# Will this change to a Trainium2 kernel pass its check?

The kernel runs 3 model parts in a row (falcon, hunyuan, whisper) on the 8 cores of one Trainium2 chip. It is written with Tile and Bass and kept as a source tree under src/, which a build step joins into one file. The check builds it, runs it in the instruction-level simulator with the race detector on, and compares the outputs with a reference. The source before the change passes.

## The change

~~~diff
--- a/src/common/handover.py
+++ b/src/common/handover.py
@@ -25,7 +25,7 @@
             n = min(width, self.cols - c0)
             if n > 0:
                 src = rows[64 * h:64 * h + SHARE * n_tiles, :n]
-                tokens_to_all(self.batch, self.x[c][:, :, c0:c0 + n], src)
+                tokens_to_all(self.batch, self.x[c][:, :, c0:c0 + n], src, counted=True)
                 self.sent.append(slice(c0, c0 + n))
                 self.layer.nc.vector.tensor_copy(self.own[at:at + SHARE * n_tiles, c0:c0 + n], src)
     def finish(self, c):
--- a/src/common/norms.py
+++ b/src/common/norms.py
@@ -29,14 +29,14 @@
     for bank, on_act, ks in groups:
         for i, k in enumerate(ks):
             scale_shift(L.nc, out(k), bank[:, i, :], scale(k), shift(k), on_act)
-def rms_heads(L, z, out, squares, sums, engine=None, meanwhile=None):
+def head_roots(L, z, squares, sums):
     nc, (rows, heads, width) = L.nc, z.shape
     sums = sums.next()[0:rows, 0:heads]
     for i in range(heads):
         nc.scalar.activation(squares.next()[0:rows, :], z[:, i, :], ACT.Square, accum_out=sums[:, i:i + 1])
     rsqrt(nc, sums, sums, L.eps, 1.0 / width)
-    if meanwhile is not None:
-        meanwhile()
-    (engine or nc.gpsimd).tensor_tensor(out, z, repeated(sums, width), ALU.mult)
+    return sums
+def scale_heads(engine, out, z, roots):
+    engine.tensor_tensor(out, z, repeated(roots, z.shape[2]), ALU.mult)
     return out
 
--- a/src/common/ownership.py
+++ b/src/common/ownership.py
@@ -8,6 +8,6 @@
     send(L, out, in_, alone, rearrange="R (S j) t f -> S (t j) R f", sizes={"j": SHARE, "t": in_.shape[1]})
 def tokens_to_columns(L, out, in_):
     send(L, out, in_, rearrange="R (t j) (S n) -> S (R j) t n", sizes={"j": SHARE, "n": out.shape[2]})
-def tokens_to_all(batch, out, in_):
-    batch.send(out, in_, repeat="R (t a) f -> S (R a) t f", sizes={"t": out.shape[1]})
+def tokens_to_all(batch, out, in_, counted=False):
+    batch.send(out, in_, counted, repeat="R (t a) f -> S (R a) t f", sizes={"t": out.shape[1]})
 
--- a/src/falcon/mlp.py
+++ b/src/falcon/mlp.py
@@ -100,16 +100,15 @@
     end = len(blocks) - 1
     batch_ends = (2, end) if last else (end,)
     L.hand_over.reserve(c, len(batch_ends))
-    L.exchange.open([b.parts for b in blocks] + [b.rows for b in blocks], 2 * len(blocks), counted=True)
+    L.exchange.open([b.parts for b in blocks] + [b.rows for b in blocks], len(blocks) + len(store_after), counted=True)
     def pass_on(n):
-        rows, cols = blocks[n].rows, blocks[n].cols
-        slot = lambda r: rows[:, r, cols]
-        L.hand_over.send(c, slot(0), blocks[n].lo, blocks[n].width)
+        L.hand_over.send(c, blocks[n].rows[:, 0, blocks[n].cols], blocks[n].lo, blocks[n].width)
         if n in batch_ends:
             L.hand_over.finish(c)
-        stored = store_after.get(n)
-        store = (lambda: store_rows(L, stored[0], c, stored[1])) if stored else None
-        to_rank_0(L, slot, slot(0), [rows[:, 1:, cols]], store, in_place=True)
+    def collect(n):
+        rows, lo = store_after[n]
+        slot = lambda r: rows[:, r, :]
+        to_rank_0(L, slot, slot(0), [rows[:, 1:, :]], lambda: store_rows(L, rows, c, lo), in_place=True)
     def compute(n):
         send_partials(L, blocks[n], down_block(L, blocks[n]))
     def finish(n, on_pe=False):
@@ -118,8 +117,9 @@
         guest, enter = L.fill.emit, L.arena.enter
         run_steps(
             (compute, 0), (guest,), (compute, 1), (guest,), (finish, 0), (pass_on, 0), (compute, 2), (guest,), (finish, 1),
-            (compute, 3), (pass_on, 1), (guest,), (compute, 4), (enter, "f_end"),
+            (pass_on, 1), (compute, 3), (guest,), (compute, 4), (enter, "f_end"),
             (guest,), (finish, 2, True), (pass_on, 2), (guest,), (finish, 3, True), (pass_on, 3), (finish, 4, True), (pass_on, 4),
+            (collect, 1), (collect, 2), (collect, 4),
         )
         L.fill.drain()
     else:
@@ -128,6 +128,9 @@
             finish(n)
             if n:
                 pass_on(n - 1)
+            if n - 1 in store_after:
+                collect(n - 1)
         pass_on(end)
+        collect(end)
     L.exchange.close()
 
--- a/src/hunyuan/cross.py
+++ b/src/hunyuan/cross.py
@@ -2,7 +2,7 @@
 from src.common.elementwise import add, mul, repeated
 from src.common.exchange import send
 from src.common.matmul import accumulate, contract, turn, turn_blocks
-from src.common.norms import rms_heads, rsqrt
+from src.common.norms import head_roots, rsqrt, scale_heads
 from src.common.ordering import scoped
 from src.common.softmax import divide_by_sum, negated_max
 from src.common.types import ACT, BF16, F32
@@ -23,7 +23,8 @@
     contract(nc, bank[:], [(L.memT[:, k, 128 * i:128 * i + 128], L.wckv[:, :, k, :]) for k in range(8)])
     add(nc, z[:], bank[:].rearrange("p a (h e) -> p (a h) e", e=E), L.bckv[:].rearrange("p (a e) -> p a e", e=E))
     nc.gpsimd.tensor_copy(L.vc[:, i, :, 0:E], z[:, 2:4, :])
-    L.kn[i] = rms_heads(L, z[:, 0:2, :], L.zn.next()[:, 0:2, :], L.squares, L.square_sums)
+    roots = head_roots(L, z[:, 0:2, :], L.squares, L.square_sums)
+    L.kn[i] = scale_heads(nc.gpsimd, L.zn.next()[:, 0:2, :], z[:, 0:2, :], roots)
 @scoped
 def text_gain(L):
     nc = L.nc
--- a/src/hunyuan/layer.py
+++ b/src/hunyuan/layer.py
@@ -27,7 +27,7 @@
     L.m01, L.part01, L.mod01 = L.keep("m01", [128, 8, 22]), L.keep("part01", [128, 22]), L.keep("mod01", [128, 22])
     L.m2, L.part2 = L.keep("m2", [128, 8, 11]), L.keep("part2", [128, 11])
     L.exchange.reserve([L.m01])
-    first_section(L)
+    first_section(L, behind=x.tile(0)[:, 0:1])
     alloc_qkv_phase(L)
     alloc_heads(L)
     for unit in (begin_mod01, mod01, first_rows, finish_mod01, first_tiles, more_tiles):
@@ -75,10 +75,10 @@
     nc.gpsimd.memset(L.vc[:, :, :, E:E + 1], 1.0)
     nc.gpsimd.memset(L.kc[64:128, :, :], 0.0)
     run_steps(
-        (qkv_norm, L, 0), (qkv_matmul, L, 1), (qk_turn, L, 0), (qkv_norm, L, 1), (qkv_matmul, L, 2), (ln_moments, L, 1, 0, 3),
-        (qk_turn, L, 1), (qkv_norm, L, 2), (qkv_matmul, L, 3), (qk_turn, L, 2), (ln_moments, L, 1, 3), (ln_roots, L, 1),
-        (ln_apply, L, 4), (ln_apply, L, 5), (qkv_norm, L, 3), (mod2, L), (turn_tiles, L, 4, 5), (qkv_matmul, L, 4), (qk_turn, L, 3),
-        (qkv_norm, L, 4), (qkv_matmul, L, 5), (qkv_norm, L, 5), (early_max, L, 1), (qk_turn, L, 4), (qk_turn, L, 5),
+        (qkv_norm, L, 0), (qkv_matmul, L, 1), (qkv_norm, L, 1), (qk_turn, L, 0), (qkv_matmul, L, 2), (qkv_norm, L, 2), (qk_turn, L, 1),
+        (ln_moments, L, 1, 0, 3), (qkv_matmul, L, 3), (qkv_norm, L, 3), (qk_turn, L, 2), (ln_moments, L, 1, 3), (ln_roots, L, 1),
+        (early_max, L, 0), (ln_apply, L, 4), (ln_apply, L, 5), (mod2, L), (qk_turn, L, 3), (turn_tiles, L, 4, 5), (qkv_matmul, L, 4),
+        (qkv_norm, L, 4), (qkv_matmul, L, 5), (qkv_norm, L, 5), (qk_turn, L, 4), (early_max, L, 1), (qk_turn, L, 5),
     )
     self_attention(L, lambda: keep_warm(L, 3, "pv"), lambda: text_turn(L))
 def output(L):
--- a/src/hunyuan/plan.py
+++ b/src/hunyuan/plan.py
@@ -48,13 +48,13 @@
 def head_vectors(L):
     L.head_rows = Rows(L.heads, L.keep("head_rows", [20, E], BF16), tuple(HEAD_COLUMNS), E)
     return [L.head_rows.load(L.ins)]
-def first_section(L):
+def first_section(L, behind):
     L.wm01, m01 = w_mod(L, 0, 2 * D, "w_mod01", pieces=2)
     L.wm2, m2 = w_mod(L, 2 * D, D, "w_mod2")
     w_q, w_k, w_v = w_qkv(L)
     L.stream.section("hunyuan_first", [
-        cond_row(L), [w_q, w_v], m01, [*mod01_bias(L), *head_vectors(L)], m2, [w_k, *qkv_bias(L)],
-    ])
+        cond_row(L), m01, [w_q, w_v], [*mod01_bias(L), *head_vectors(L)], m2, [w_k, *qkv_bias(L)],
+    ], behind=behind)
 def text_section(L):
     L.stream.section("hunyuan_text", [text(L), late_vectors(L)])
 def load_o(L):
--- a/src/hunyuan/qkv.py
+++ b/src/hunyuan/qkv.py
@@ -1,17 +1,16 @@
 from src.common.arena import BankRing, Ring, Shelf
 from src.common.elementwise import add
 from src.common.matmul import accumulate, contract, turn_blocks
-from src.common.norms import normalise, rms_heads, rsqrt, scale_groups, turn_groups
+from src.common.norms import head_roots, normalise, rsqrt, scale_groups, scale_heads, turn_groups
 from src.common.ordering import scoped
 from src.common.types import ACT, BF16, F32, P
-from src.hunyuan.attn import early_max
 from src.hunyuan.config import D, E, KT, NT, SL, T
 GROUPS = (
     (range(0, 4), [(D // 4 * i, D // 4 * (i + 1)) for i in range(4)]),
     (range(4, 6), [(0, 512), (1024, D), (512, 768), (768, 1024)]),
 )
 def alloc_qkv_phase(L):
-    L.xn, L.acc, L.qn = {}, {}, {}
+    L.xn, L.acc, L.qk_z, L.qk_roots = {}, {}, {}, {}
     L.ln_stats = [L.keep("ln_stats", [P, len(tts), 27]) for tts, _ in GROUPS]
     L.st = {tt: stats[:, i, :] for stats, (tts, _) in zip(L.ln_stats, GROUPS) for i, tt in enumerate(tts)}
     L.xh = Ring(L, "xh", [P, D], BF16, 4)
@@ -68,16 +67,17 @@
         contract(nc, v[:], [(h, L.wqkv[2][:, k, :])], opens=k == 0, closes=k == KT - 1)
 @scoped
 def qkv_norm(L, tt):
-    nc, (qk, v), z = L.nc, L.acc[tt], L.z.next()
+    nc, (qk, v) = L.nc, L.acc[tt]
+    z = L.qk_z[tt] = L.z.next()
     by_head = lambda ap: ap.rearrange("p (a e) -> p a e", e=E)
     add(nc, z[:], qk[:].rearrange("p a (h e) -> p (a h) e", e=E), by_head(L.bqkv[:, 0:2 * SL]))
     add(nc, L.V[:, tt, :, 0:E], by_head(v[:]), by_head(L.bqkv[:, 2 * SL:3 * SL]))
-    last = {"engine": nc.vector, "meanwhile": lambda: early_max(L, 0)} if tt == NT - 1 else {}
-    L.qn[tt] = rms_heads(L, z[:], L.zn.next()[:], L.squares, L.square_sums, **last)
+    L.qk_roots[tt] = head_roots(L, z[:], L.squares, L.square_sums)
 @scoped
 def qk_turn(L, tt):
-    nc, bank = L.nc, L.turn_banks.next()
-    turn_blocks(L, bank[0:E], [L.qn[tt][:, i, :] for i in range(4)])
+    nc, bank, zn = L.nc, L.turn_banks.next(), L.zn.next()
+    scale_heads(nc.vector, zn[:], L.qk_z[tt][:], L.qk_roots[tt])
+    turn_blocks(L, bank[0:E], [zn[:, i, :] for i in range(4)])
     cols = slice(P * tt, P * tt + P)
     nc.scalar.copy(L.qT[0:E, :, cols], bank[0:E, 0:2, :])
     nc.scalar.activation(L.kT[0:E, :, cols], bank[0:E, 2:4, :], ACT.Copy, scale=L.gk[:, 0:1])
~~~

## Review

The change touches the hand-over batch, the falcon down projection, the query-key normalisation and the order of the first Hunyuan section. This reading of src/falcon/mlp.py asks what a block of the down projection holds and sends before the change.

~~~text
$ cat -n src/falcon/mlp.py | sed -n '1,80p'
1	from src.common.arena import Ring
2	from src.common.elementwise import gelu
3	from src.common.exchange import Batch, to_rank_0
4	from src.common.mlp import finish_sums
5	from src.common.ordering import run_steps
6	from src.common.ownership import SHARE
7	from src.common.pipeline import Step
8	from src.common.types import BF16, F32, KB, N_CORES, P
9	from src.falcon.config import CHUNKS, CT, CTOK, FT, HB, KT
10	from src.falcon.weave import TO_VEC
11	def up_chunk(L, c):
12	    nc, w = L.nc, L.w
13	    L.hid[c] = hid = alloc_hid(L, c)
14	    for f0 in range(0, FT, 2):
15	        tag = "s" if f0 % 4 else "acc"
16	        yield L.h2_here[c][0]
17	        yield lambda: w.bank_free(tag, 2)
18	        banks = [w.take_bank(tag) for _ in range(2)]
19	        ps = [L.psum("up_ps", [P, CTOK], F32, b) for b in banks]
20	        for g in range(4):
21	            yield L.h2_here[c][g]
22	            h = L.h2[c][g][:].rearrange("p r (k t) -> p k r t", k=4)
23	            for b in range(2):
24	                f = f0 + b
25	                for kk in range(4):
26	                    k = 4 * g + kk
27	                    weights = L.w_up[f // 4][:, k, (f % 4) * P:(f % 4 + 1) * P]
28	                    nc.tensor.matmul(ps[b][:], weights, h[:, kk], start=(k == 0), stop=(k == KT - 1))
29	                t_ps = w.pe(4 * CTOK)
30	                if b == 0:
31	                    yield
32	        for b in range(2):
33	            f = f0 + b
34	            gelu(nc, hid[f][:], ps[b][:], L.cols("b_up", f))
35	            w.release_bank(tag, banks[b], w.act(580, t_ps + TO_VEC))
36	def alloc_hid(L, c):
37	    return Ring(L, "hid", [P, CTOK], BF16, FT, f"hid_{c}").all()
38	def up_section(L, c):
39	    L.hid[c] = hid = alloc_hid(L, c)
40	    h = lambda k: L.h2[c][k // 4][:].rearrange("p r (k t) -> p k r t", k=4)[:, k % 4]
41	    w = lambda f, k: L.w_up[f // 4][:, k, (f % 4) * P:(f % 4 + 1) * P]
42	    steps = []
43	    for f in range(FT):
44	        bank = L.mlp_banks[f % len(L.mlp_banks)]
45	        empty = lambda f=f, bank=bank: gelu(L.nc, hid[f][:], bank[:], L.cols("b_up", f))
46	        frees = L.w_up[f // 4].tiles() if f % 4 == 3 else ()
47	        steps.append(Step(bank, bank[:], [(w(f, k), h(k)) for k in range(KT)], empty, [hid[f]], frees))
48	    L.pipelines.run("up", steps, L.h2[c], [L.cols.tile])
49	class Block:
50	    def __init__(self, L, c, lo, width, slot, rows, rows_lo):
51	        self.c, self.lo, self.width, self.slot = c, lo, width, slot
52	        self.at = 2 * N_CORES * lo
53	        self.parts = L.sb("parts", [P, N_CORES, width], BF16, "parts", self.at)
54	        self.rows, self.cols = rows, slice(rows_lo, rows_lo + width)
55	def down_block(L, block):
56	    width, hid = block.width, L.hid[block.c]
57	    stage = L.sb("stage", [P, 2, CT, width], BF16, "stage", block.at)
58	    tokens = lambda f, i: hid[f][:].rearrange("p (r i) -> p i r", i=CT)[:, i, :]
59	    cols = lambda f: L.w_down[:, f, :].rearrange("p (h n) -> p h n", h=2)[:, :, block.lo:block.lo + width]
60	    steps = []
61	    for i, bank in enumerate(L.mlp_banks):
62	        ps = bank[:, :2 * width].rearrange("p (h n) -> p h n", h=2)
63	        empty = lambda i=i, ps=ps: L.nc.scalar.copy(stage[:, :, i, :], ps)
64	        steps.append(Step(bank, ps, [(tokens(f, i), cols(f)) for f in range(FT)], empty, [stage] if i == CT - 1 else []))
65	    L.pipelines.run("down", steps, [*hid, *L.w_down.tiles()])
66	    return stage
67	def send_partials(L, block, stage):
68	    batch = Batch(L)
69	    for h in range(2):
70	        batch.send(block.parts[64 * h:64 * h + 64], stage[:, h], counted=True, rearrange="R (S a) i f -> S (a i) R f")
71	    batch.wait([block.parts[:]])
72	def finish_block(L, block, on_pe=False):
73	    width, parts, out = block.width, block.parts, block.rows[:, 0, block.cols]
74	    residual = L.x2[block.c][:].rearrange("p n f -> p (n f)")[:, block.lo:block.lo + width]
75	    if on_pe:
76	        how = {"bank": L.bank("sum", [P, width], F32, block.slot % 2)[:]}
77	    else:
78	        how = {"scratch": L.sb("sum4", [P, 4, width], F32, "sum4", 4 * KB * (block.slot % 2))[:]}
79	    L.exchange.beside_signals(finish_sums(L, out, parts, residual, **how))
80	def store_rows(L, rows, c, lo):
~~~

The last lines showed Block, send_partials and finish_block, but not which blocks exist or what store_after holds. This reading of the rest of src/falcon/mlp.py asks how store_after, rows and the exchange count are set up.

~~~text
$ cat -n src/falcon/mlp.py | sed -n '80,140p'
80	def store_rows(L, rows, c, lo):
81	    out = L.out[c * CTOK:(c + 1) * CTOK, :].rearrange("(t r a) (h n) -> h t a r n", t=CT, r=N_CORES, h=2)
82	    for h in range(2):
83	        for t in range(CT):
84	            p0 = 64 * h + SHARE * t
85	            L.nc.sync.dma_start(out=out[h, t, :, :, lo:lo + rows.shape[2]], in_=rows[p0:p0 + SHARE])
86	def blocks_of(L, c):
87	    stores = [(HB, HB), (HB,), (HB // 2, HB // 2)] if c == CHUNKS - 1 else [(HB, HB), (HB, HB)]
88	    blocks, store_after, lo = [], {}, 0
89	    for widths in stores:
90	        store_lo = lo
91	        rows = L.sb("rows", [P, N_CORES, sum(widths)], BF16, "rows", 2 * N_CORES * lo)
92	        for width in widths:
93	            blocks.append(Block(L, c, lo, width, len(blocks), rows, lo - store_lo))
94	            lo += width
95	        store_after[len(blocks) - 1] = (rows, store_lo)
96	    return blocks, store_after
97	def down_chunk(L, c):
98	    last = c == CHUNKS - 1
99	    blocks, store_after = blocks_of(L, c)
100	    end = len(blocks) - 1
101	    batch_ends = (2, end) if last else (end,)
102	    L.hand_over.reserve(c, len(batch_ends))
103	    L.exchange.open([b.parts for b in blocks] + [b.rows for b in blocks], 2 * len(blocks), counted=True)
104	    def pass_on(n):
105	        rows, cols = blocks[n].rows, blocks[n].cols
106	        slot = lambda r: rows[:, r, cols]
107	        L.hand_over.send(c, slot(0), blocks[n].lo, blocks[n].width)
108	        if n in batch_ends:
109	            L.hand_over.finish(c)
110	        stored = store_after.get(n)
111	        store = (lambda: store_rows(L, stored[0], c, stored[1])) if stored else None
112	        to_rank_0(L, slot, slot(0), [rows[:, 1:, cols]], store, in_place=True)
113	    def compute(n):
114	        send_partials(L, blocks[n], down_block(L, blocks[n]))
115	    def finish(n, on_pe=False):
116	        finish_block(L, blocks[n], on_pe)
117	    if last:
118	        guest, enter = L.fill.emit, L.arena.enter
119	        run_steps(
120	            (compute, 0), (guest,), (compute, 1), (guest,), (finish, 0), (pass_on, 0), (compute, 2), (guest,), (finish, 1),
121	            (compute, 3), (pass_on, 1), (guest,), (compute, 4), (enter, "f_end"),
122	            (guest,), (finish, 2, True), (pass_on, 2), (guest,), (finish, 3, True), (pass_on, 3), (finish, 4, True), (pass_on, 4),
123	        )
124	        L.fill.drain()
125	    else:
126	        for n in range(end + 1):
127	            compute(n)
128	            finish(n)
129	            if n:
130	                pass_on(n - 1)
131	        pass_on(end)
132	    L.exchange.close()
~~~

Batch and to_rank_0 come from src/common/exchange.py, and the lines of blocks_of showed three stores for the last chunk and two for another. This reading asks how counted sends, the opened count and in_place work.

~~~text
$ cat -n src/common/exchange.py | sed -n '1,80p'
1	from concourse import bass
2	from concourse.libnrt import TRN2_NUM_CORES_PER_NODE, PhysicalAddress, get_dma_mask_from_physical, logical_to_physical_core_id
3	from src.common.types import CHIP, ENG, N_CORES
4	class Exchange:
5	    def __init__(self, tc):
6	        self.tc, self.nc, self.block, self.cc, self.reserved = tc, tc.nc, None, None, []
7	    def reserve(self, buffers, sends=1):
8	        self.reserved.append((buffers, sends))
9	    def open(self, buffers, sends, counted=False):
10	        self.close()
11	        for more, n in self.reserved:
12	            buffers, sends = [*buffers, *more], sends + n
13	        self.reserved.clear()
14	        shared = list({b.tensor.name: b[:] for b in buffers}.values())
15	        self.block = self.tc.collective(replica_groups=CHIP, shared_outs=shared, sems=sends + counted)
16	        self.cc = self.block.__enter__()
17	        self.count_sem = self.cc.sems[-1] if counted else None
18	        self.left, self.counted, self.sources = list(self.cc.sems[:sends]), 0, []
19	    def close(self):
20	        if self.block is not None:
21	            assert not self.left, f"{len(self.left)} sends of the block were not made"
22	            if self.sources:
23	                self.cc.wait_inc(self.count_sem, self.counted, acquire_for_writing=self.sources, block_collective=True)
24	            self.block.__exit__(None, None, None)
25	            self.block = None
26	    def take_sem(self):
27	        return self.left.pop(0)
28	    def beside_signals(self, inst):
29	        for signal in self.cc.barrier_signals:
30	            self.tc.declare_no_dep(inst.ins, signal, reason="a part that this core alone writes")
31	class Batch:
32	    def __init__(self, L):
33	        self.exchange, self.sem, self.inc = L.exchange, L.exchange.take_sem(), 0
34	    def send(self, out, in_, counted=False, **pattern):
35	        x = self.exchange
36	        how = {"local_sem": x.count_sem} if counted else {}
37	        self.inc += x.cc.remote_dma_broadcast_einops(out, in_, remote_sem=self.sem, **how, **pattern)
38	        if counted:
39	            x.counted += x.nc.gpsimd.remote_dma_broadcast_local_sem_inc
40	            x.sources.append(in_)
41	    def wait(self, buffers, alone=False):
42	        self.exchange.cc.wait_inc(self.sem, self.inc, acquire=buffers, block_collective=alone)
43	def send(L, out, in_, alone=False, **pattern):
44	    batch = Batch(L)
45	    batch.send(out, in_, **pattern)
46	    batch.wait([out], alone)
47	def gather(L, out, in_):
48	    send(L, out, in_, repeat="R p f -> S p R f")
49	def scatter(L, out, in_, alone=False):
50	    send(L, out, in_, alone, rearrange="R p S f -> S p R f")
51	ARMS = 2 * TRN2_NUM_CORES_PER_NODE
52	def rank_of(arm):
53	    return arm.logical % N_CORES
54	def core_at(arm, rank):
55	    logical = (arm.logical - rank_of(arm) + rank) % TRN2_NUM_CORES_PER_NODE
56	    return PhysicalAddress.from_phys(logical_to_physical_core_id(logical, arm.node_id_4, trn_type="TRN2"))
57	def engines_to(source, target):
58	    return get_dma_mask_from_physical(source.phys, target.phys)
59	def to_rank_0(L, slot, in_, acquire, store=None, in_place=False):
60	    x, sem, arrive = L.exchange, L.exchange.take_sem(), {}
61	    for arm in x.tc.SwitchCoreId([ENG.Pool, ENG.SP] if store else [ENG.Pool], n=ARMS):
62	        rank, root = rank_of(arm), core_at(arm, 0)
63	        masks = {r: engines_to(core_at(arm, r), root) for r in range(in_place, N_CORES)}
64	        arrive.setdefault(rank, sum(m.bit_count() for m in masks.values()))
65	        assert arrive[rank] == sum(m.bit_count() for m in masks.values())
66	        if rank in masks:
67	            trigger = x.cc.remote_dma(
68	                slot(rank), in_, remote_sem=sem, pid=root.pnc, routing_id=root.rid, dma_engine_mask=masks[rank]
69	            )
70	            if in_place:
71	                x.beside_signals(trigger)
72	        if rank == 0:
73	            x.cc.wait_inc(sem, arrive[rank], acquire=acquire)
74	            if store:
75	                store()
76	def to_partner(L, moves, acquire):
77	    x, sem, share = L.exchange, L.exchange.take_sem(), 16 // len(moves)
78	    for arm in x.tc.SwitchCoreId([ENG.Pool], n=ARMS):
79	        peer = core_at(arm, rank_of(arm) ^ 1)
80	        assert engines_to(arm.pa, peer) == 0xFFFF, "the cores of a pair reach each other over every engine"
~~~

A counted send adds its in_ to sources, and Exchange.close waits on count_sem with these as acquire_for_writing; to_rank_0 in place leaves rank 0 out and only rank 0 waits. With the change each send of `RowsHandOver` needs count_sem of a counted exchange. This search of src asks who uses the hand-over and which exchanges are opened as counted.

~~~text
$ grep -rnE 'hand_over|RowsHandOver|tokens_to_all|exchange\.open|exchange\.close|exchange\.reserve|counted' src
src/hunyuan/layer.py:29:    L.exchange.reserve([L.m01])
src/hunyuan/layer.py:69:    L.exchange.open([L.m2, L.Kall, L.Vall, *L.mixg], 5)
src/hunyuan/layer.py:116:    L.exchange.open([L.m345, *L.cAll, L.rall, L.x2tok], 6)
src/hunyuan/layer.py:149:    L.exchange.open([*L.recv, *L.outg.values()], 2 * NT - 1)
src/whisper/layer.py:54:    L.exchange.open(receive_buffers(L, Shelf(L, "rec")), 10)
src/whisper/layer.py:72:    L.exchange.close()
src/schedule.py:1:from src.common.handover import ColumnsHandOver, RowsHandOver
src/schedule.py:8:    x1 = RowsHandOver(H, ("x_lo", "x_hi"), (4, 2), 1408, "x_own")
src/common/handover.py:2:from src.common.ownership import SHARE, tokens_to_all
src/common/handover.py:4:class RowsHandOver:
src/common/handover.py:18:        self.layer.exchange.reserve([self.x[c]], batches)
src/common/handover.py:28:                tokens_to_all(self.batch, self.x[c][:, :, c0:c0 + n], src)
src/common/handover.py:39:        self.layer.exchange.reserve([self.buffer])
src/common/ownership.py:11:def tokens_to_all(batch, out, in_):
src/common/exchange.py:9:    def open(self, buffers, sends, counted=False):
src/common/exchange.py:15:        self.block = self.tc.collective(replica_groups=CHIP, shared_outs=shared, sems=sends + counted)
src/common/exchange.py:17:        self.count_sem = self.cc.sems[-1] if counted else None
src/common/exchange.py:18:        self.left, self.counted, self.sources = list(self.cc.sems[:sends]), 0, []
src/common/exchange.py:23:                self.cc.wait_inc(self.count_sem, self.counted, acquire_for_writing=self.sources, block_collective=True)
src/common/exchange.py:34:    def send(self, out, in_, counted=False, **pattern):
src/common/exchange.py:36:        how = {"local_sem": x.count_sem} if counted else {}
src/common/exchange.py:38:        if counted:
src/common/exchange.py:39:            x.counted += x.nc.gpsimd.remote_dma_broadcast_local_sem_inc
src/falcon/traffic.py:13:    L.exchange.open([L.recv[0]], 1)
src/falcon/traffic.py:15:    L.exchange.open(L.h2[0], 4)
src/falcon/traffic.py:17:    L.exchange.open([L.recv[1]], 1)
src/falcon/traffic.py:21:    L.exchange.open(L.h2[1], 4)
src/falcon/layer.py:63:def start(L, hand_over):
src/falcon/layer.py:64:    nc, L.hand_over = L.nc, hand_over
src/falcon/layer.py:83:    L.exchange.open(L.hag, LN_SHARES)
src/falcon/mlp.py:70:        batch.send(block.parts[64 * h:64 * h + 64], stage[:, h], counted=True, rearrange="R (S a) i f -> S (a i) R f")
src/falcon/mlp.py:102:    L.hand_over.reserve(c, len(batch_ends))
src/falcon/mlp.py:103:    L.exchange.open([b.parts for b in blocks] + [b.rows for b in blocks], 2 * len(blocks), counted=True)
src/falcon/mlp.py:107:        L.hand_over.send(c, slot(0), blocks[n].lo, blocks[n].width)
src/falcon/mlp.py:109:            L.hand_over.finish(c)
src/falcon/mlp.py:132:    L.exchange.close()
~~~

The search showed down_chunk to be the one counted exchange and RowsHandOver to be made in src/schedule.py with chunks 4 and 2; in the last chunk the collects now come after the arena enters f_end. This search asks where the regions rows, stage, parts, x_lo, x_hi, x_own and f_end are placed.

~~~text
$ grep -rnE 'f_end|"rows"|"stage"|"parts"|x_hi|x_lo|x_own|"sum4"|"zn"|"z"' src
src/hunyuan/mlp.py:36:        tp = L.bank("rows", [128, 8, 128], BF16, i)
src/hunyuan/qkv.py:18:    L.z = Ring(L, "z", [P, 4, E], F32, 3)
src/hunyuan/qkv.py:19:    L.zn = Ring(L, "zn", [P, 4, E], BF16, 4)
src/whisper/layer.py:9:from src.whisper.layernorm import ln_gathered, ln_input, take_x_own
src/whisper/layer.py:47:    take_x_own(L)
src/whisper/plan.py:9:    shelf = Shelf(L, "rows")
src/whisper/self_attn.py:77:    contract(nc, yps[:, 0:COLS], [(L.ident[0:T, :], L.x_own[:])], opens=False, closes=False)
src/whisper/layernorm.py:43:def take_x_own(L):
src/whisper/layernorm.py:44:    L.x_own = L.const.tile("x_own", [T, COLS], BF16)
src/whisper/layernorm.py:45:    own_columns(L, L.x_own[:], L.x)
src/schedule.py:8:    x1 = RowsHandOver(H, ("x_lo", "x_hi"), (4, 2), 1408, "x_own")
src/common/handover.py:17:            self.own = self.layer.sb("x_own", [SHARE * sum(self.chunks), self.cols], BF16, self.own_region)
src/common/memory_map.py:4:    "f_ln", "f_att0", "f_att1", "f_up0", "f_down0", "f_up1", "f_down1", "f_end",
src/common/memory_map.py:21:    "ln": (196.5, 2, "f_ln", "f_ln"), "keep": (198.5, 7.5, "f_ln", "f_end"),
src/common/memory_map.py:22:    "x2_0": (116.5, 4, "f_att1", "f_down0"), "x2_1": (120.5, 4, "f_att1", "f_end"),
src/common/memory_map.py:28:    "stage": (76.5, 16, "f_down0", "f_end"), "parts": (94.5, 16, "f_down0", "f_end"),
src/common/memory_map.py:29:    "rows": (148.5, 16, "f_down0", "f_end"), "sum4": (168.5, 8, "f_down0", "f_end"),
src/common/memory_map.py:32:    "x_lo": (176.5, 11, "f_down0", "h_qkv"), "x_hi": (52.5, 5.5, "f_down1", "h_qkv"), "x_own": (124.5, 2.75, "f_down0", "h_out"),
src/common/memory_map.py:36:    "xh": (0, 11, "f_down1", "h_qkv"), "hT": (16, 16.5, "f_end", "h_qkv"),
src/common/memory_map.py:37:    "zn": (36, 2.75, "f_end", "h_out"), "z": (43.5, 4.125, "f_end", "h_out"), "text": (127.25, 13.5, "h_qkv", "h_out"),
src/common/memory_map.py:53:    "x": (162.75, 2.75, "h_up", "w_self"), "rows": (165.5, 4, "h_up", "w_mlp"),
src/common/memory_map.py:78:        "up": (0, 1, 2, 3, 4, 5), "rows": (6, 7), "down": ((0, 1, 2), (3, 4, 5)), "sum": (0,),
src/falcon/mlp.py:53:        self.parts = L.sb("parts", [P, N_CORES, width], BF16, "parts", self.at)
src/falcon/mlp.py:57:    stage = L.sb("stage", [P, 2, CT, width], BF16, "stage", block.at)
src/falcon/mlp.py:78:        how = {"scratch": L.sb("sum4", [P, 4, width], F32, "sum4", 4 * KB * (block.slot % 2))[:]}
src/falcon/mlp.py:91:        rows = L.sb("rows", [P, N_CORES, sum(widths)], BF16, "rows", 2 * N_CORES * lo)
src/falcon/mlp.py:121:            (compute, 3), (pass_on, 1), (guest,), (compute, 4), (enter, "f_end"),
~~~

Region rows spans f_down0 to f_end at 148.5 KB for 16 KB, so the phase f_end still covers it, and the ring z has 3 slots and zn 4. This reading of src/hunyuan/qkv.py asks how large the square_sums ring is and who takes from z, zn and the banks.

~~~text
$ cat -n src/hunyuan/qkv.py | sed -n '1,80p'
1	from src.common.arena import BankRing, Ring, Shelf
2	from src.common.elementwise import add
3	from src.common.matmul import accumulate, contract, turn_blocks
4	from src.common.norms import normalise, rms_heads, rsqrt, scale_groups, turn_groups
5	from src.common.ordering import scoped
6	from src.common.types import ACT, BF16, F32, P
7	from src.hunyuan.attn import early_max
8	from src.hunyuan.config import D, E, KT, NT, SL, T
9	GROUPS = (
10	    (range(0, 4), [(D // 4 * i, D // 4 * (i + 1)) for i in range(4)]),
11	    (range(4, 6), [(0, 512), (1024, D), (512, 768), (768, 1024)]),
12	)
13	def alloc_qkv_phase(L):
14	    L.xn, L.acc, L.qn = {}, {}, {}
15	    L.ln_stats = [L.keep("ln_stats", [P, len(tts), 27]) for tts, _ in GROUPS]
16	    L.st = {tt: stats[:, i, :] for stats, (tts, _) in zip(L.ln_stats, GROUPS) for i, tt in enumerate(tts)}
17	    L.xh = Ring(L, "xh", [P, D], BF16, 4)
18	    L.z = Ring(L, "z", [P, 4, E], F32, 3)
19	    L.zn = Ring(L, "zn", [P, 4, E], BF16, 4)
20	    L.squares = L.kept.ring("squares", [P, E], BF16, 2)
21	    L.square_sums = L.kept.ring("square_sums", [P, 4], F32, 4)
22	    L.ln_banks = BankRing(L, "ln", [P, 1024], BF16)
23	    L.qk_banks = BankRing(L, "qk", [P, 2, SL], F32)
24	    L.v_banks = BankRing(L, "v", [P, SL], F32)
25	    L.turn_banks = BankRing(L, "turn", [P, 4, P], BF16)
26	def alloc_heads(L):
27	    nc, heads = L.nc, Shelf(L, "heads")
28	    L.qT, L.kT = heads.tile("qT", [P, 2, T], BF16), heads.tile("kT", [P, 2, T], BF16)
29	    L.V = heads.tile("V", [P, NT, 2, E + 1], BF16)
30	    nc.gpsimd.memset(L.qT[64:128, :, :], 0.0)
31	    nc.gpsimd.memset(L.kT[64:128, :, :], 0.0)
32	    nc.gpsimd.memset(L.kT[96:97, :, :], 1.0)
33	    nc.gpsimd.memset(L.V[:, :, :, E:E + 1], 1.0)
34	@scoped
35	def ln_moments(L, group, first=0, last=4):
36	    tts, parts = GROUPS[group]
37	    for i in range(first, last):
38	        for tt in tts:
39	            L.nc.vector.bn_stats(L.st[tt][:, 6 * i:6 * i + 6], L.x.tile(tt)[:, slice(*parts[i])])
40	    if last == len(parts):
41	        for tt in tts:
42	            L.nc.vector.bn_aggr(L.st[tt][:, 24:26], L.st[tt][:, 0:24])
43	@scoped
44	def ln_roots(L, group):
45	    stats = L.ln_stats[group]
46	    rsqrt(L.nc, stats[:, :, 26], stats[:, :, 25], L.eps)
47	@scoped
48	def ln_apply(L, tt):
49	    st = L.st[tt]
50	    L.xn[tt] = L.xh.next()
51	    normalise(L.nc, L.xn[tt][:], L.x.tile(tt), st[:, 24:25], st[:, 26:27])
52	@scoped
53	def turn_tiles(L, *tts):
54	    width = P * len(tts)
55	    view = lambda bank: bank[:, 0:4 * width].rearrange("p (k c) -> p k c", c=width)
56	    groups = [(view(L.ln_banks.next()), act, range(k, min(k + 4, KT))) for k, act in ((0, False), (4, True), (8, False))]
57	    turn_groups(L, groups, lambda k: [L.xn[tt][:, k::KT] for tt in tts])
58	    cols = slice(P * tts[0], P * tts[0] + width)
59	    scale, shift = (lambda k: L.mod01[:, KT + k:KT + k + 1]), (lambda k: L.mod01[:, k:k + 1])
60	    scale_groups(L, groups, lambda k: L.hT[:, k, cols], scale, shift)
61	@scoped
62	def qkv_matmul(L, tt):
63	    nc = L.nc
64	    qk, v = L.acc[tt] = L.qk_banks.next(), L.v_banks.next()
65	    for k in range(KT):
66	        h = L.hT[:, k, P * tt:P * tt + P]
67	        accumulate(nc, [(qk[:, i, :], h, L.wqkv[i][:, k, :], i == 0 and k == 0, k == KT - 1) for i in range(2)])
68	        contract(nc, v[:], [(h, L.wqkv[2][:, k, :])], opens=k == 0, closes=k == KT - 1)
69	@scoped
70	def qkv_norm(L, tt):
71	    nc, (qk, v), z = L.nc, L.acc[tt], L.z.next()
72	    by_head = lambda ap: ap.rearrange("p (a e) -> p a e", e=E)
73	    add(nc, z[:], qk[:].rearrange("p a (h e) -> p (a h) e", e=E), by_head(L.bqkv[:, 0:2 * SL]))
74	    add(nc, L.V[:, tt, :, 0:E], by_head(v[:]), by_head(L.bqkv[:, 2 * SL:3 * SL]))
75	    last = {"engine": nc.vector, "meanwhile": lambda: early_max(L, 0)} if tt == NT - 1 else {}
76	    L.qn[tt] = rms_heads(L, z[:], L.zn.next()[:], L.squares, L.square_sums, **last)
77	@scoped
78	def qk_turn(L, tt):
79	    nc, bank = L.nc, L.turn_banks.next()
80	    turn_blocks(L, bank[0:E], [L.qn[tt][:, i, :] for i in range(4)])
~~~

The rings have 3, 4 and 4 slots; the lines so far did not show what early_max reads. The early_max of set 0 now comes before qkv_matmul of tiles 4 and 5. This reading of src/hunyuan/attn.py asks which query and key columns it reads.

~~~text
$ cat -n src/hunyuan/attn.py | sed -n '1,80p'
1	from src.common.arena import BankRing, Ring
2	from src.common.matmul import contract
3	from src.common.ordering import run_steps, scoped
4	from src.common.ownership import heads_to_tokens
5	from src.common.softmax import divide_by_sum, negated_max
6	from src.common.types import ACT, ALU, BF16, F32, NB, P
7	from src.hunyuan.config import E, NT, SL, T
8	Q = T // 2
9	class Unit:
10	    def __init__(self, L, half, head, mix):
11	        self.half, self.head, self.mix, self.neg = half, head, mix, L.neg.next()
12	def alloc_attention(L):
13	    L.max_banks = BankRing(L, "max", [P, NB], F32)
14	    L.score_banks = BankRing(L, "scores", [P, 2, NB], F32)
15	    L.pt = Ring(L, "pt", [P, NT, Q], BF16, 3)
16	    L.mix = Ring(L, "mix", [P, 3, SL], BF16, 2)
17	    L.neg = L.kept.ring("neg", [P, 3, 2], F32, 4)
18	    L.neg_bf = L.kept.ring("neg_bf", [P, 3], BF16, 4)
19	    L.rec = L.kept.ring("rec", [P, 3], F32, 2)
20	    mixes = [L.mix.next() for _ in range(2)]
21	    L.units = [Unit(L, half, head, mixes[half]) for half in range(2) for head in range(2)]
22	def maxima(L, n, part, i, bank=None):
23	    u, cut = L.units[n], 512 if n < 2 else 384
24	    keys = slice(cut, T) if part else slice(0, cut)
25	    bank = bank or L.max_banks.next()
26	    scores = bank[:, 0:keys.stop - keys.start]
27	    q0 = Q * u.half + P * i
28	    contract(L.nc, scores, [(L.qT[:, u.head, q0:q0 + P], L.kT[:, u.head, keys])])
29	    negated_max(L.nc, u.neg[:, i, part:part + 1], scores)
30	def max_row(L, n):
31	    nc, u, row, neg = L.nc, L.units[n], L.bank("row", [P, Q], F32), L.neg_bf.next()
32	    nc.vector.tensor_tensor(neg[:], u.neg[:, :, 0], u.neg[:, :, 1], ALU.min)
33	    for i in range(3):
34	        contract(nc, row[96:97, P * i:P * i + P], [(neg[:, i:i + 1], L.ident[:])])
35	    nc.scalar.copy(L.qT[96:97, u.head, Q * u.half:Q * u.half + Q], row[96:97, :])
36	def exp_scores(L, n, k):
37	    u, bank = L.units[n], L.score_banks.next()
38	    if k == 0:
39	        u.pt = L.pt.next()
40	    for j in range(2):
41	        keys = slice(P * (2 * k + j), P * (2 * k + j) + P)
42	        contract(L.nc, bank[:, j, 0:Q], [(L.kT[:, u.head, keys], L.qT[:, u.head, Q * u.half:Q * u.half + Q])])
43	    L.nc.scalar.activation(u.pt[:, 2 * k:2 * k + 2, :], bank[:, :, 0:Q], ACT.Exp)
44	def weigh_values(L, n, i):
45	    u = L.units[n]
46	    if i == 0:
47	        u.pv = L.bank("pv", [P, 3, E + 1], F32)
48	    contract(L.nc, u.pv[:, i, :], [(u.pt[:, k, P * i:P * i + P], L.V[:, k, u.head, :]) for k in range(NT)])
49	    if i == 2:
50	        cols = slice(E * u.head, E * u.head + E)
51	        divide_by_sum(L.nc, u.mix[:, :, cols], u.pv[:, :, 0:E], u.pv[:, :, E], L.rec.next()[:])
52	@scoped
53	def early_max(L, n):
54	    for i in range(3):
55	        maxima(L, n, 0, i, L.bank("early_max", [P, NB], F32, (n, i)))
56	@scoped
57	def self_attention(L, second, last):
58	    def E_(n, k):
59	        exp_scores(L, n, k)
60	    def V(n, i):
61	        weigh_values(L, n, i)
62	    def M(n, part, i):
63	        maxima(L, n, part, i)
64	    def R(n):
65	        max_row(L, n)
66	    def X(half):
67	        heads_to_tokens(L, L.mixg[half][:], L.units[2 * half].mix[:], alone=half == 1)
68	    for n in range(2):
69	        for i in range(3):
70	            maxima(L, n, 1, i, L.bank("late_max", [P, NB], F32, (n, i)))
71	        if n == 0:
72	            second()
73	            R(0)
74	    run_steps(
75	        (E_, 0, 0), (R, 1), (M, 2, 0, 0), (E_, 0, 1), (M, 2, 1, 0), (M, 2, 0, 1), (E_, 0, 2), (M, 2, 1, 1), (M, 2, 0, 2),
76	        (E_, 1, 0), (M, 2, 1, 2), (V, 0, 0), (R, 2), (M, 3, 0, 0), (E_, 1, 1), (V, 0, 1), (M, 3, 1, 0), (M, 3, 0, 1),
77	        (E_, 1, 2), (M, 3, 1, 1), (V, 0, 2), (M, 3, 0, 2), (E_, 2, 0), (M, 3, 1, 2), (V, 1, 0), (R, 3),
78	        (E_, 2, 1), (V, 1, 1), (E_, 2, 2), (V, 1, 2), (X, 0),
79	        (E_, 3, 0), (V, 2, 0), (E_, 3, 1), (V, 2, 1), (E_, 3, 2), (last,), (V, 2, 2), (V, 3, 0), (V, 3, 1), (V, 3, 2), (X, 1),
80	    )
~~~

The answer was shown: maxima of part 0 with n below 2 reads kT columns 0 to 511. Hazards now open: a read of tile 3 keys before qk_turn 3, count_sem reached from the batches of send_partials and of the hand-over, root and z reuse, collects after f_end. What order does run_steps give?

~~~text
$ cat -n src/common/ordering.py | sed -n '1,60p'
1	from concourse import mybir
2	def scoped(fn):
3	    def run(L, *args, **kw):
4	        tag = "_".join([fn.__name__, *(str(a) for a in args if isinstance(a, (int, str)))])
5	        with L.nc.named_scope(tag):
6	            return fn(L, *args, **kw)
7	    return run
8	def start_after(tc, inst, before, reason):
9	    info = mybir.DependencyInfo(mybir.DependencyClass.Sync, mybir.DependencyReason.DATA)
10	    tc.add_manual_dep(inst, before.ins.name, info, reason=reason)
11	def apart(tc, inst, other, reason):
12	    tc.declare_no_dep(inst.ins, getattr(other, "ins", other), reason=reason)
13	def hold_until(engine, ap):
14	    return engine.keepalive_nop([engine.lower_ap(ap)])
15	def run_steps(*steps):
16	    for fn, *args in steps:
17	        fn(*args)
18	class Fill:
19	    def __init__(self):
20	        self.units = []
21	    def add(self, fn, *args):
22	        self.units.append((fn, args))
23	    def emit(self, n=1):
24	        for _ in range(min(n, len(self.units))):
25	            fn, args = self.units.pop(0)
26	            fn(*args)
27	    def drain(self):
28	        self.emit(len(self.units))
~~~

run_steps calls its steps in list order. Lines 1 to 80 of src/hunyuan/qkv.py did not show what writes kT, beyond the memsets at lines 31 and 32. This search asks for every place in src/hunyuan where kT or qT is written or read, so that an earlier writer of the tile 3 key columns would show, along with the values of NT and T.

~~~text
$ grep -rnE '\bkT\b|\bqT\b|^(NT|T|E|SL|D|KT)\b.*=' src/hunyuan
src/hunyuan/config.py:2:T, D, H, E = 768, 1408, 16, 88
src/hunyuan/config.py:3:KT = D // 128
src/hunyuan/config.py:4:NT = T // 128
src/hunyuan/config.py:8:SL = D // 8
src/hunyuan/attn.py:28:    contract(L.nc, scores, [(L.qT[:, u.head, q0:q0 + P], L.kT[:, u.head, keys])])
src/hunyuan/attn.py:35:    nc.scalar.copy(L.qT[96:97, u.head, Q * u.half:Q * u.half + Q], row[96:97, :])
src/hunyuan/attn.py:42:        contract(L.nc, bank[:, j, 0:Q], [(L.kT[:, u.head, keys], L.qT[:, u.head, Q * u.half:Q * u.half + Q])])
src/hunyuan/qkv.py:28:    L.qT, L.kT = heads.tile("qT", [P, 2, T], BF16), heads.tile("kT", [P, 2, T], BF16)
src/hunyuan/qkv.py:30:    nc.gpsimd.memset(L.qT[64:128, :, :], 0.0)
src/hunyuan/qkv.py:31:    nc.gpsimd.memset(L.kT[64:128, :, :], 0.0)
src/hunyuan/qkv.py:32:    nc.gpsimd.memset(L.kT[96:97, :, :], 1.0)
src/hunyuan/qkv.py:82:    nc.scalar.copy(L.qT[0:E, :, cols], bank[0:E, 0:2, :])
src/hunyuan/qkv.py:83:    nc.scalar.activation(L.kT[0:E, :, cols], bank[0:E, 2:4, :], ACT.Copy, scale=L.gk[:, 0:1])
~~~

The diff of src/hunyuan/layer.py showed the step list and the new argument behind of first_section. This reading asks which order the first part of the Hunyuan layer has and whether qk_turn of tile 3 could have run before the list.

~~~text
$ cat -n src/hunyuan/layer.py | sed -n '14,92p'
14	from src.hunyuan.mlp import (
15	    alloc_ffn, down_finish, down_matmul, gate_rows, own_gate, prepare_up, residual_rows, split_gate, up_first, up_second,
16	)
17	from src.hunyuan.output import centre, co_part, o_group, residual_base, spread, turn_mix
18	from src.hunyuan.plan import first_section, load_down, load_mod345_up, load_o, second_section, text_section
19	from src.hunyuan.qkv import alloc_heads, alloc_qkv_phase, ln_apply, ln_moments, ln_roots, qk_turn, qkv_matmul, qkv_norm, turn_tiles
20	from src.hunyuan.vectors import mod_finish, mod_matvec, silu_cond, turn_head_vectors, turn_vectors
21	COLS = [slice(128 * j, 128 * j + 128) for j in range(33)]
22	def start(L, x, x_next, host):
23	    L.x, L.x_next = x, x_next
24	    L.eps, L.modT = L.eps_of[EPS], L.keep("modT", [128, 66])
25	    L.cols = Columns(L.keep("cols", [128, sum(COLUMNS.values())]), COLUMNS)
26	    L.heads = Columns(L.keep("heads", [E, sum(HEAD_COLUMNS.values())]), HEAD_COLUMNS)
27	    L.m01, L.part01, L.mod01 = L.keep("m01", [128, 8, 22]), L.keep("part01", [128, 22]), L.keep("mod01", [128, 22])
28	    L.m2, L.part2 = L.keep("m2", [128, 8, 11]), L.keep("part2", [128, 11])
29	    L.exchange.reserve([L.m01])
30	    first_section(L)
31	    alloc_qkv_phase(L)
32	    alloc_heads(L)
33	    for unit in (begin_mod01, mod01, first_rows, finish_mod01, first_tiles, more_tiles):
34	        host.fill.add(unit, L)
35	def begin_mod01(L):
36	    silu_cond(L)
37	    ln_moments(L, 0)
38	def mod01(L):
39	    mod_matvec(L, "mod01", L.wm01, [slice(t, D, KT) for t in range(KT)], L.part01[:])
40	    gather(L, L.m01[:], L.part01[:])
41	    ln_roots(L, 0)
42	    turn_head_vectors(L)
43	def first_rows(L):
44	    for tt in range(4):
45	        ln_apply(L, tt)
46	def finish_mod01(L):
47	    mod_finish(L, L.m01[:], L.mod01[:], L.b01[:])
48	    scale = L.mod01[:, KT:]
49	    L.nc.vector.tensor_scalar(scale, scale, 1.0, None, ALU.add)
50	def first_tiles(L):
51	    L.hT = L.sb("hT", [128, KT, T], BF16, "hT")
52	    turn_tiles(L, 0, 1)
53	def more_tiles(L):
54	    turn_tiles(L, 2, 3)
55	    qkv_matmul(L, 0)
56	def mod2(L):
57	    mod_matvec(L, "mod2", L.wm2, COLS[0:KT], L.part2[:])
58	    gather(L, L.m2[:], L.part2[:])
59	def mod345(L):
60	    mod_matvec(L, "mod345", L.wm345, COLS, L.part345[:])
61	    gather(L, L.m345[:], L.part345[:])
62	def add_b_co(L):
63	    add(L.nc, L.x1T[:], L.x1T[:], repeated(L.cols("b_co", 0, KT), OWN))
64	def attention(L):
65	    nc = L.nc
66	    L.Kall = L.sb("Kall", [128, 8, 2, M_TXT], BF16, "Kall")
67	    L.Vall = L.sb("Vall", [128, 8, 2, 2, E + 1], BF16, "Vall")
68	    L.mixg = Ring(L, "mixg", [HALF, 8, SL], BF16, 2).all()
69	    L.exchange.open([L.m2, L.Kall, L.Vall, *L.mixg], 5)
70	    text_section(L)
71	    load_o(L)
72	    alloc_attention(L)
73	    L.kc = L.keep("kc", [128, 2, M_TXT], BF16)
74	    L.vc = L.keep("vc", [128, 2, 2, E + 1], BF16)
75	    nc.gpsimd.memset(L.vc[:, :, :, E:E + 1], 1.0)
76	    nc.gpsimd.memset(L.kc[64:128, :, :], 0.0)
77	    run_steps(
78	        (qkv_norm, L, 0), (qkv_matmul, L, 1), (qk_turn, L, 0), (qkv_norm, L, 1), (qkv_matmul, L, 2), (ln_moments, L, 1, 0, 3),
79	        (qk_turn, L, 1), (qkv_norm, L, 2), (qkv_matmul, L, 3), (qk_turn, L, 2), (ln_moments, L, 1, 3), (ln_roots, L, 1),
80	        (ln_apply, L, 4), (ln_apply, L, 5), (qkv_norm, L, 3), (mod2, L), (turn_tiles, L, 4, 5), (qkv_matmul, L, 4), (qk_turn, L, 3),
81	        (qkv_norm, L, 4), (qkv_matmul, L, 5), (qkv_norm, L, 5), (early_max, L, 1), (qk_turn, L, 4), (qk_turn, L, 5),
82	    )
83	    self_attention(L, lambda: keep_warm(L, 3, "pv"), lambda: text_turn(L))
84	def output(L):
85	    nc = L.nc
86	    gate = Gate(L.tc, "cross_values")
87	    second_section(L, gate)
88	    nc.scalar.preload_act_table_set("natural_log_exp_and_others")
89	    L.xpT = L.sb("xpT", [128, KT, OWN], F32, "xpT")
90	    L.x1T = L.sb("x1T", [128, KT, OWN], F32, "x1T")
91	    L.x1b = L.sb("x1b", [128, KT, OWN], BF16, "x1b")
92	    L.mixT = L.sb("mixT", [128, KT, OWN], BF16, "mixT")
~~~

qk_turn of tile tt writes rows 0 to 87 of its 128 columns, the memsets fill rows 64 to 127, and the new list puts early_max 0 ahead of qk_turn 3, so columns 384 to 511 lack rows 0 to 63. This search asks how the libraries treat a read of unwritten memory.

~~~text
$ grep -rnE '[Uu]ninit|[Uu]nwritten|never written|not written|before (it is |being )?writ|no writer|without a write' lib/concourse
(library or docs, not printed)
~~~

The library stub says that reads of unwritten bytes or another tensor's raise by default. The grep of lib pointed to lib/concourse/bass_interp_rust.pyi lines 453 to 465 for the check of uninitialised reads. This reading asks what that check tracks and whether it raises or only logs.

~~~text
$ cat -n lib/concourse/bass_interp_rust.pyi | sed -n '440,475p'
(library or docs, not printed)
~~~

The stub describes a tracker of each byte's last writer. The key columns of tile 3 weigh most, because early_max 0 is emitted ahead of the qk_turn that writes them. What does the check report for the changed kernel?

## Verdict

1. The change splits normalisation between qkv_norm and qk_turn, counts hand-over sends, delays rank-0 collects, holds the first Hunyuan loads behind x tile 0, and moves early_max 0.
2. Exchange count: down_chunk, the one counted exchange, asks for 5+3 or 4+2 send semaphores, and send_partials plus collect take the same; the hand-over has its own reservation. Exchange.close waits for all counted sources.
3. Collects: region rows lasts through f_end (memory_map.py line 29); the remote writes miss slot 0.
4. Rings: at most two tiles sit between norm and turn, against 3 z slots and 4 square_sums slots.
5. The risk that weighs most: maxima with n 0 and part 0 reads kT columns 0 to 511 (attn.py lines 23 to 28). Columns 384 to 511 are tile 3, written by qk_turn 3 (qkv.py line 83). Before, early_max 0 ran inside qkv_norm 5, after qk_turn 3. Now the list has it ahead of qk_turn 3, and run_steps keeps list order.
6. The memsets of kT cover rows 64 to 127, so rows 0 to 63 of those columns are unwritten, or hold another tensor's bytes. The simulator's tracker raises on such bytes by default. The outcome is likely a bad read.

Forecast: bad read.

## The check

~~~text
tile_stack_falcon_hunyuan_whisper.py: 49 modules, 2963 lines
E   concourse.bass_interp.WorkerFailure: Worker process crashed during simulation: 2 (exit code 1), 3 (exit code 1), 4 (exit code 1), 6 (exit code 1), 7 (exit code 1), 8 (exit code 1)
E   Worker 2 raised RuntimeError: Attempt to read data for sbuf tensor kT_432_4424 (id: 288) accessed memory that's potentially conflicting with
E     - w_o_44_173 (debug: Some(OpDebugInfo(OpDebugInfoData { op_name: None, tensorizer_id: None, filename: Some("tile_stack_falcon_hunyuan_whisper.py"), lineno: Some(136), bass_funcname: Some("common_arena__Arena.tile"), kernel_name: Some("test_tile_stack_falcon_hunyuan_whisper:timed_kernel"), 
E    [len(self.mem_ids) = 621]
E   caused by RuntimeError: in instruction I-6777: OpDebugInfo(OpDebugInfoData { op_name: None, tensorizer_id: None, filename: Some("tile_stack_falcon_hunyuan_whisper.py"), lineno: Some(319), bass_funcname: Some("common_matmul__contract"), kernel_name: Some("test_tile_stack_falcon_hunyuan_whisper:timed_kernel/hunyuan_attn__early_max_0"), 
E   (The other workers' errors are in this exception's `raised`, and on stderr.)
1 failed
~~~

## Finding the cause

The check named kT of the scope hunyuan_attn early_max_0, read in contract, with bytes last written by w_o: a bad read as weighed. This search in src/hunyuan/layer.py asks for the exact step lines of the changed list, so that early_max 0 can be put behind qk_turn 3.

~~~text
$ grep -rnE '\(early_max, L|\(qk_turn, L|\(ln_apply, L, 4' src/hunyuan/layer.py
78:        (qkv_norm, L, 0), (qkv_matmul, L, 1), (qkv_norm, L, 1), (qk_turn, L, 0), (qkv_matmul, L, 2), (qkv_norm, L, 2), (qk_turn, L, 1),
79:        (ln_moments, L, 1, 0, 3), (qkv_matmul, L, 3), (qkv_norm, L, 3), (qk_turn, L, 2), (ln_moments, L, 1, 3), (ln_roots, L, 1),
80:        (early_max, L, 0), (ln_apply, L, 4), (ln_apply, L, 5), (mod2, L), (qk_turn, L, 3), (turn_tiles, L, 4, 5), (qkv_matmul, L, 4),
81:        (qkv_norm, L, 4), (qkv_matmul, L, 5), (qkv_norm, L, 5), (qk_turn, L, 4), (early_max, L, 1), (qk_turn, L, 5),
~~~

Line 80 of src/hunyuan/layer.py has early_max 0 ahead of qk_turn 3, and the other steps stand as in the change. The patch moves this one step behind qk_turn 3. Does the check still find a read of kT bytes that its own tensor did not write?

The message names a read of kT in contract, scope hunyuan_attn early_max_0, that meets bytes last written through w_o. The maxima of part 0 for n 0 reads key columns 0 to 511 (src/hunyuan/attn.py lines 23 to 28). Columns 384 to 511 belong to tile 3, and qk_turn 3 writes their rows 0 to 87. The memsets in alloc_heads fill rows 64 to 127, so rows 0 to 63 of these columns hold old bytes until qk_turn 3. Before the change, qkv_norm of tile 5 ran early_max 0, after qk_turn 3. The changed list in src/hunyuan/layer.py line 80 puts early_max 0 ahead of qk_turn 3, and run_steps emits in list order, so the write was emitted behind the read.

~~~diff
--- a/src/hunyuan/layer.py
+++ b/src/hunyuan/layer.py
@@ -77,7 +77,7 @@
     run_steps(
         (qkv_norm, L, 0), (qkv_matmul, L, 1), (qkv_norm, L, 1), (qk_turn, L, 0), (qkv_matmul, L, 2), (qkv_norm, L, 2), (qk_turn, L, 1),
         (ln_moments, L, 1, 0, 3), (qkv_matmul, L, 3), (qkv_norm, L, 3), (qk_turn, L, 2), (ln_moments, L, 1, 3), (ln_roots, L, 1),
-        (early_max, L, 0), (ln_apply, L, 4), (ln_apply, L, 5), (mod2, L), (qk_turn, L, 3), (turn_tiles, L, 4, 5), (qkv_matmul, L, 4),
+        (ln_apply, L, 4), (ln_apply, L, 5), (mod2, L), (qk_turn, L, 3), (early_max, L, 0), (turn_tiles, L, 4, 5), (qkv_matmul, L, 4),
         (qkv_norm, L, 4), (qkv_matmul, L, 5), (qkv_norm, L, 5), (qk_turn, L, 4), (early_max, L, 1), (qk_turn, L, 5),
     )
     self_attention(L, lambda: keep_warm(L, 3, "pv"), lambda: text_turn(L))
~~~

The kernel likely passes: early_max 0 then reads columns that qk_turn 0 to 3 have written, and banks 0 to 2 go to turn_tiles afterwards in program order. The open point is the height of the counted semaphore, which the first run likely already went past without an error.

~~~text
tile_stack_falcon_hunyuan_whisper.py: 49 modules, 2963 lines
Relative error of output 0 in the simulator: 4.727e-03
Relative error of output 1 in the simulator: 5.481e-03
Relative error of output 2 in the simulator: 7.037e-03
1 passed
~~~

## Why

In the changed step list of src/hunyuan/layer.py, early_max 0 stood ahead of qk_turn 3, and run_steps calls the steps in list order. Through maxima in src/hunyuan/attn.py, early_max 0 reads columns 0 to 511 of kT. Columns 384 to 511 belong to tile 3: qk_turn 3 writes their rows 0 to 87, and the memsets in alloc_heads cover rows 64 to 127, so rows 0 to 63 were still unwritten through kT. The failing run named kT, early_max_0 and a conflict with w_o, but not the columns. Moving that one step behind qk_turn 3, with the rest of the change kept, made the check pass. Here early_max 0 failed ahead of qk_turn 3 and held behind it: inside qkv_norm 5 before the change, directly after qk_turn 3 in the version that passed.

Read before the verdict: src/falcon/mlp.py:1-80, src/falcon/mlp.py:80-140, src/common/exchange.py:1-80, src/hunyuan/qkv.py:1-80, src/hunyuan/attn.py:1-80, src/common/ordering.py:1-60, src/hunyuan/layer.py:14-92, lib/concourse/bass_interp_rust.pyi:440-475.
